# Will this change to a Trainium2 kernel pass its check?

The kernel runs 3 model parts in a row (gemma270, modernb, openelm) on the 8 cores of one Trainium2 chip. It is written with Tile and Bass and kept as a source tree under src/, which a build step joins into one file. The check builds it, runs it in the instruction-level simulator with the race detector on, and compares the outputs with a reference. The source before the change passes.

## The change

~~~diff
--- a/src/common/pipe.py
+++ b/src/common/pipe.py
@@ -1,5 +1,5 @@
 from contextlib import contextmanager
-from src.common.hw import BANK_BYTES, F32, width
+from src.common.hw import BANK_BYTES, BANK_F32, F32, width
 from src.common.order import after
 PE, DVE, ACTE = "pe", "dve", "act"
 class Pipe:
@@ -100,6 +100,13 @@
         return ins
     def pe(self, emit, reads=(), banks=()):
         return self.step(PE, emit, reads, (), banks)
+    def fill(self, tile, bank, n):
+        zeros, ident, pe = self.core.warm.operand(), self.core.tile("ident"), self.core.nc.tensor
+        def emit():
+            for _ in range(n):
+                done = pe.matmul(tile[:, 0:BANK_F32], ident[:], zeros[:], start=True, stop=True)
+            return done
+        self.pe(emit, reads=[zeros, ident], banks=[bank])
     def dve(self, emit, reads=(), writes=(), banks=(), **how):
         return self.step(DVE, emit, reads, writes, banks, **how)
     def act(self, emit, reads=(), writes=(), banks=(), **how):
--- a/src/common/warm.py
+++ b/src/common/warm.py
@@ -6,13 +6,15 @@
     def __init__(self, core):
         self.core = core
         self.zeros = None
+    def operand(self):
+        if self.zeros is None:
+            self.zeros = self.core.tile("zeros")
+            self.core.nc.vector.memset(self.zeros[:], 0.0)
+        return self.zeros
     def fill(self, last, ns):
-        core, n = self.core, round(ns / COLUMN_NS / BANK_F32)
-        if self.zeros is None:
-            self.zeros = core.tile("zeros")
-            core.nc.vector.memset(self.zeros[:], 0.0)
+        core, n, zeros = self.core, round(ns / COLUMN_NS / BANK_F32), self.operand()
         out = core.arena.bank(BANK, [BANK_F32]) if n else None
         for _ in range(n):
-            mm = core.nc.tensor.matmul(out[:, 0:BANK_F32], core.tile("ident")[:], self.zeros[:], start=True, stop=True)
+            mm = core.nc.tensor.matmul(out[:, 0:BANK_F32], core.tile("ident")[:], zeros[:], start=True, stop=True)
             after(core, mm, last)
 
--- a/src/gemma270/stretches.py
+++ b/src/gemma270/stretches.py
@@ -49,40 +49,45 @@
         att.scores(1)
         res.add_up()
         att.scores(0)
+        pipe.fill(y, 3, 4)
         att.top(1)
         res.take()
         att.shift(1)
         res.scale()
         res.rstd()
-        res.norm(), res.add()
+        res.norm()
         att.exponentials(1)
-        kv.square(), kv.scale()
+        att.normalize(1)
+        att.turn(1)
+        res.add()
+        pipe.fill(y, 3, 2)
+        kv.square()
+        att.copy(1, 0)
         att.top(0), att.shift(0)
+        att.copy(1, 1)
+        kv.scale()
+        att.exponentials(0)
         kv.add_up()
         kv.rstd()
-        att.normalize(1)
-        att.exponentials(0)
-        att.turn(1)
+        att.mix(1)
+        att.normalize(0)
+        att.turn(0)
         kv.norm()
-        att.copy(1, 0), att.copy(1, 1)
+        att.copy(0, 0), att.copy(0, 1)
         kv.project()
-        att.normalize(0)
+        att.mix(0)
         kv.key_square()
-        att.mix(1)
-        att.turn(0)
+        att.place(0, False)
         kv.key_add_up()
         kv.turn()
         kv.key_rstd()
-        att.copy(0, 0), att.copy(0, 1)
+        att.place(1, True)
         kv.combine()
-        att.mix(0)
+        out.project()
         kv.key()
         kv.value()
-        att.place(1, False), att.place(0, True)
         q.project(pipe, 0)
-        out.project()
-        q.square(pipe, 0)
-        finish(out, between=lambda: (q.project(pipe, 1), q.square(pipe, 1)))
+        finish(out, between=lambda: (q.square(pipe, 0), q.project(pipe, 1), q.square(pipe, 1)))
     return pipe.anchors, q
 def behind_a(core, i, ffn, tables=()):
     pipe, tables = Pipe(core, f"g{i}.behindA"), list(tables)
@@ -111,6 +116,7 @@
         res.take()
         att.top(4, 1), att.top(4, 2), att.shift(4)
         att.scores(3)
+        pipe.fill(ffn.bank, 3, 3)
         att.exponentials(4)
         att.top(3), att.shift(3)
         res.rstd()
@@ -131,31 +137,30 @@
         if q:
             kv.square(), kv.scale()
         att.turn(2)
+        if q:
+            kv.add_up()
+            kv.rstd()
         att.mix(3)
         att.copy(2, 0), att.copy(2, 1)
+        if q:
+            kv.norm()
+            kv.project()
+            kv.key_square()
         att.place(3, False)
-        if q:
-            kv.add_up()
         att.mix(2)
         if q:
-            kv.rstd()
-            kv.norm()
-        att.place(2, True)
-        if q:
-            kv.project()
-            kv.key_square()
-            out.project(range(1))
             kv.key_add_up()
             kv.turn()
             kv.key_rstd()
-            out.project(range(1, DIM_TILES))
+        att.place(2, True)
+        out.project()
+        if q:
             kv.combine()
             kv.key()
             kv.value()
             table(len(tables))
-            finish(out, before=lambda: q.project(pipe, 0, range(2)), between=lambda: (q.project(pipe, 0, range(2, 4)), q.square(pipe, 0)))
+            finish(out, before=lambda: q.project(pipe, 0, range(2)), between=lambda: (q.project(pipe, 0, range(2, 4)), q.square(pipe, 0), pipe.fill(two, 4, 4)))
         else:
-            out.project()
-            finish(out)
+            finish(out, between=lambda: pipe.fill(two, 4, 7))
     return pipe.anchors, q
 
~~~

## Review

The diff adds Pipe.fill, which writes a bank through pe.matmul on a tile passed by the caller. What do Pipe.step and the helpers in src/common/pipe.py order for reads, writes and banks?

~~~text
$ cat -n src/common/pipe.py | sed -n '1,80p'
1	from contextlib import contextmanager
2	from src.common.hw import BANK_BYTES, F32, width
3	from src.common.order import after
4	PE, DVE, ACTE = "pe", "dve", "act"
5	class Pipe:
6	    def __init__(self, core, name):
7	        self.core, self.name = core, name
8	        nc = core.nc
9	        self.engines = {PE: nc.tensor, DVE: nc.vector, ACTE: nc.scalar}
10	        self.sem = {e: core.tc.alloc_semaphore(f"{name}_{e}") for e in self.engines}
11	        self.count = dict.fromkeys(self.engines, 0)
12	        self.seen = {e: dict.fromkeys(self.engines, 0) for e in self.engines}
13	        self.knew = {}
14	        self.parts = {}
15	        self.bank_users = {}
16	        self.bank_tiles = {}
17	        self.used = {}
18	        self.anchors = []
19	    def bank(self, first, shape, dtype=F32):
20	        tile = self.core.arena.bank(first, shape, dtype)
21	        size = width(dtype)
22	        for n in shape:
23	            size *= n
24	        return self.adopt(tile, range(first, first + -(-size // BANK_BYTES)))
25	    def adopt(self, tile, banks):
26	        for b in banks:
27	            self.bank_tiles.setdefault(b, []).append(tile)
28	        return tile
29	    @contextmanager
30	    def section(self, func=None, behind=()):
31	        core, done = self.core, {}
32	        with core.tc.tile_critical(name=self.name, done=done) as section:
33	            if func is not None:
34	                core.act.enter(section, func)
35	            yield
36	            for tile, steps in self.used.values():
37	                for e, n in steps.items():
38	                    done.setdefault((self.sem[e], n), []).append(tile)
39	            for e, n in self.count.items():
40	                if n:
41	                    done.setdefault((self.sem[e], n), [])
42	        after(core, section, *behind)
43	        nc = core.nc
44	        self.anchors = [nc.tensor.nop(), nc.vector.nop(), nc.scalar.nop()]
45	        for x in self.anchors:
46	            after(core, x, section)
47	    def cells(self, item):
48	        tile, part = item if isinstance(item, tuple) else (item, None)
49	        mine = self.parts.setdefault(id(tile), {})
50	        cell = mine.setdefault(part, [None, {}])
51	        return tile, cell, list(mine.values()) if part is None else [cell] + ([mine[None]] if None in mine else [])
52	    def needs(self, e, reads, writes, banks):
53	        out = {}
54	        def want(f, n):
55	            if n > self.seen[e][f]:
56	                out[f] = max(out.get(f, 0), n)
57	        for x in reads:
58	            for writer, _ in self.cells(x)[2]:
59	                if writer and (writer[0] != e or e != PE):
60	                    want(*writer)
61	        for x in writes:
62	            for writer, readers in self.cells(x)[2]:
63	                for f, n in [*([writer] if writer else []), *readers.items()]:
64	                    if f != e:
65	                        want(f, n)
66	        for b in banks:
67	            for f, n in self.bank_users.get(b, {}).items():
68	                if f != e:
69	                    want(f, n)
70	        covered = lambda f, n: any(g != f and self.knew[g, m].get(f, 0) >= n for g, m in out.items())
71	        return {f: n for f, n in out.items() if not covered(f, n)}
72	    def step(self, e, emit, reads=(), writes=(), banks=(), single=True):
73	        engine = self.engines[e]
74	        needs = sorted(self.needs(e, reads, writes, banks).items())
75	        for f, n in needs:
76	            for g, m in {**self.knew[f, n], f: n}.items():
77	                self.seen[e][g] = max(self.seen[e][g], m)
78	        carried = needs.pop() if needs and single and e != PE else None
79	        for f, n in needs:
80	            engine.wait_ge(self.sem[f], n)
~~~

Those lines show waits computed from cells of reads and writes, and from bank_users of the listed banks with other engines; the end of step was not printed. Where does step attach its wait and increment, and does it record use of reads such as zeros and ident?

~~~text
$ cat -n src/common/pipe.py | sed -n '78,135p'
78	        carried = needs.pop() if needs and single and e != PE else None
79	        for f, n in needs:
80	            engine.wait_ge(self.sem[f], n)
81	        ins = emit()
82	        if carried:
83	            ins.wait_op(self.sem[carried[0]], carried[1], "sem-ge")
84	        ins.then_inc(self.sem[e], 1)
85	        n = self.count[e] = self.count[e] + 1
86	        self.knew[e, n] = {**self.seen[e], e: n}
87	        for x in reads:
88	            tile, cell, _ = self.cells(x)
89	            cell[1][e] = n
90	            self.used.setdefault(id(tile), (tile, {}))[1][e] = n
91	        for x in writes:
92	            tile, cell, cells = self.cells(x)
93	            for c in cells if not isinstance(x, tuple) else [cell]:
94	                c[0], c[1] = (e, n), {}
95	            self.used.setdefault(id(tile), (tile, {}))[1][e] = n
96	        for b in banks:
97	            self.bank_users[b] = {e: n}
98	            for tile in self.bank_tiles[b]:
99	                self.used.setdefault(id(tile), (tile, {}))[1][e] = n
100	        return ins
101	    def pe(self, emit, reads=(), banks=()):
102	        return self.step(PE, emit, reads, (), banks)
103	    def dve(self, emit, reads=(), writes=(), banks=(), **how):
104	        return self.step(DVE, emit, reads, writes, banks, **how)
105	    def act(self, emit, reads=(), writes=(), banks=(), **how):
106	        return self.step(ACTE, emit, reads, writes, banks, **how)
~~~

The diff reorders steps and adds fills on y bank 3, ffn.bank bank 3 and two bank 4 in stretches.py. Which bank does the tile y hold, and which steps stand around its fill?

~~~text
$ cat -n src/gemma270/stretches.py | sed -n '1,80p'
1	from src.common.hw import ACT
2	from src.common.pipe import Pipe
3	from src.gemma270.attend import BANK_KEYS, Attention
4	from src.gemma270.config import A, B, DIM_TILES
5	from src.gemma270.project import Output, norm_tiles
6	from src.gemma270.qkv import KeysValues, Queries
7	def finish(out, before=lambda: None, between=lambda: None):
8	    out.square()
9	    before()
10	    out.add_up()
11	    out.scale()
12	    out.rstd()
13	    between()
14	    out.norm(), out.add()
15	    out.second_square(), out.second()
16	    out.add_up()
17	    out.second_rstd()
18	def first(core):
19	    pipe = Pipe(core, "g0.first")
20	    y, one, two, mix = (pipe.bank(b, [BANK_KEYS]) for b in (3, 4, 5, 6))
21	    att = Attention(pipe, 0, A, {1: (one, 0, 4), 0: (two, 0, 5)}, (0, 1), [(mix, 0, 6), (y, 0, 3)], (y, 508, 3))
22	    out = Output(pipe, 0, A, (y, 0, 3), (two, 0, 5), norm_tiles(core, A.size))
23	    with pipe.section(ACT.Exp):
24	        att.rows()
25	        for b in (1, 0):
26	            att.begin(b)
27	        for b in (1, 0):
28	            att.exponentials(b)
29	            att.normalize(b)
30	            att.turn(b)
31	            att.copy(b, 0), att.copy(b, 1)
32	        for b in (1, 0):
33	            att.finish(b, b)
34	        out.project()
35	        finish(out)
36	    return pipe.anchors
37	def behind_b(core, i, ffn):
38	    pipe = Pipe(core, f"g{i}.behindB")
39	    sums, y, one, two, mix = (pipe.bank(b, [BANK_KEYS]) for b in (1, 3, 4, 5, 6))
40	    att = Attention(pipe, i, A, {1: (one, 0, 4), 0: (two, 0, 5)}, (0, 7), [(mix, 0, 6), (y, 0, 3)], (y, 508, 3))
41	    tiles = norm_tiles(core, B.size)
42	    res = ffn.residual(pipe, (sums, 0, 1), tiles)
43	    kv = KeysValues(pipe, i, B, (sums, 128, 1), (one, 0, 4), (ffn.bank, 0, 2), (sums, 256, 1), tiles)
44	    out = Output(pipe, i, A, (y, 0, 3), (two, 0, 5), norm_tiles(core, A.size))
45	    q = Queries(core, i, B, [(mix, 6), (one, 4)])
46	    with pipe.section(ACT.Exp):
47	        res.square()
48	        att.rows()
49	        att.scores(1)
50	        res.add_up()
51	        att.scores(0)
52	        att.top(1)
53	        res.take()
54	        att.shift(1)
55	        res.scale()
56	        res.rstd()
57	        res.norm(), res.add()
58	        att.exponentials(1)
59	        kv.square(), kv.scale()
60	        att.top(0), att.shift(0)
61	        kv.add_up()
62	        kv.rstd()
63	        att.normalize(1)
64	        att.exponentials(0)
65	        att.turn(1)
66	        kv.norm()
67	        att.copy(1, 0), att.copy(1, 1)
68	        kv.project()
69	        att.normalize(0)
70	        kv.key_square()
71	        att.mix(1)
72	        att.turn(0)
73	        kv.key_add_up()
74	        kv.turn()
75	        kv.key_rstd()
76	        att.copy(0, 0), att.copy(0, 1)
77	        kv.combine()
78	        att.mix(0)
79	        kv.key()
80	        kv.value()
~~~

Step waits for the last user of a listed bank when that is another engine, so fill is ordered, but nothing there protects the bank's contents. In behind_b y is bank 3, passed to Attention also as (y, 508, 3). What does Attention keep in y and when is it read?

~~~text
$ cat -n src/gemma270/attend.py | sed -n '1,80p'
1	from src.common.arena import view
2	from src.common.hw import ACT, ALU, AX, BF16, F32, P
3	from src.gemma270.config import A, B, EPS, HEAD
4	BANK_KEYS = 512
5	TOPS, SHIFT, TOTAL, INV = 0, 4, 5, 6
6	def key_tile(j):
7	    return (A, j) if j < A.key_tiles else (B, j - A.key_tiles)
8	class Attention:
9	    def __init__(self, pipe, i, g, score, turn, mix, sums):
10	        core = pipe.core
11	        self.pipe, self.core, self.g, self.s = pipe, core, g, f"g{i}."
12	        self.score, self.turn_banks, self.mixes, self.sums = score, turn, mix, sums
13	        self.turned = [view(pipe.bank(b, [5 * P], BF16), 5, P) for b in turn]
14	        self.p = [core.tmp("probs", [P, 1280], BF16) for _ in range(2)]
15	        self.pt = [core.tmp("turned", [P, 10, P], BF16) for _ in range(2)]
16	        self.stats = core.tmp("g_stats", [P, g.blocks, 8], F32)
17	        self.q, self.rq, self.out = (core.tile(self.s + t + g.tag) for t in ("q", "rq", "mix"))
18	        self.ident, self.mask = core.tile("ident"), core.tile("g.mask")
19	        self.order = []
20	    def keys(self, b):
21	        return 256 * (b + 1)
22	    def parts(self, b):
23	        return [(c, min(BANK_KEYS, self.keys(b) - BANK_KEYS * c)) for c in range(-(-self.keys(b) // BANK_KEYS))]
24	    def buffer(self, b):
25	        return self.order.index(b) % 2
26	    def banks(self, b):
27	        return [self.score[b][2] + c for c, _ in self.parts(b)]
28	    def scores_of(self, b, c=None):
29	        tile, at, _ = self.score[b]
30	        return tile[:, at : at + self.keys(b)] if c is None else tile[:, at + BANK_KEYS * c : at + BANK_KEYS * c + self.parts(b)[c][1]]
31	    def stat(self, b, column, n=1):
32	        return self.stats[:, b - self.g.first_block, column : column + n]
33	    def rows(self):
34	        core, nc, n = self.core, self.core.nc, self.g.blocks
35	        sq, (tile, at, bank) = core.tile(self.s + "qsq" + self.g.tag), self.sums
36	        sums, log, eps = tile[:, at : at + n], core.tmp("g_rows", [P, n], F32, 1), core.eps(HEAD * EPS)
37	        def add():
38	            for b in range(n):
39	                for e in range(2):
40	                    done = nc.tensor.matmul(sums[:, b : b + 1], sq[:, e, b].rearrange("p h q -> p (h q)"), core.tile("ones")[:, 0:1], start=e == 0, stop=e == 1)
41	            return done
42	        self.pipe.pe(add, reads=[sq, core.tile("ones")], banks=[bank])
43	        self.pipe.act(lambda: nc.scalar.activation(log[:], sums, ACT.Ln, bias=eps), reads=[core.tile("eps")], writes=[log], banks=[bank])
44	        self.pipe.act(lambda: nc.scalar.activation(self.rq[:], log[:], ACT.Exp, scale=-0.5), reads=[log], writes=[self.rq])
45	    def scores(self, b, only=None):
46	        self.order += [b] if b not in self.order else []
47	        nc, q, last = self.core.nc, self.q[:, :, b - self.g.first_block], len(self.parts(b)) - 1
48	        for c, size in self.parts(b):
49	            if only is not None and c != only:
50	                continue
51	            owner, j = key_tile(4 * c)
52	            keys, ps = self.core.tile(self.s + "keys" + owner.tag), self.scores_of(b, c)
53	            def emit():
54	                for e in range(2):
55	                    pick = keys[:, :, e, 16 * j : 16 * j + size // 8].rearrange("p r (j i) -> p j r i", i=16)
56	                    done = nc.tensor.matmul(ps, q[:, e].rearrange("p h q -> p (h q)"), pick, start=e == 0, stop=e == 1 and c < last)
57	                if c == last:
58	                    done = nc.tensor.matmul(ps[:, size - 256 : size], self.ident[:], self.mask[:], start=False, stop=True)
59	                return done
60	            self.pipe.pe(emit, reads=[self.q, keys, self.ident, self.mask], banks=[self.banks(b)[c]])
61	    def top(self, b, only=None):
62	        for c, _ in self.parts(b):
63	            if only is None or c == only:
64	                out, x = self.stat(b, TOPS + c), self.scores_of(b, c)
65	                self.pipe.dve(lambda: self.core.nc.vector.tensor_reduce(out, x, AX.X, ALU.max, negate=True), writes=[(self.stats, (b, TOPS + c))], banks=[self.banks(b)[c]])
66	    def shift(self, b):
67	        v, n, stat = self.core.nc.vector, len(self.parts(b)), lambda c: self.stat(b, c)
68	        scale = self.rq[:, b - self.g.first_block : b - self.g.first_block + 1]
69	        key = lambda c: (self.stats, (b, c))
70	        if n == 3:
71	            self.pipe.dve(lambda: v.tensor_tensor(stat(TOPS), stat(TOPS), stat(TOPS + 1), ALU.min), reads=[key(TOPS), key(TOPS + 1)], writes=[key(TOPS)])
72	        if n == 1:
73	            emit = lambda: v.tensor_tensor(stat(SHIFT), stat(TOPS), scale, ALU.mult)
74	        else:
75	            emit = lambda: v.scalar_tensor_tensor(stat(SHIFT), stat(TOPS), stat(TOPS + n - 1), scale, ALU.min, ALU.mult)
76	        self.pipe.dve(emit, reads=[key(TOPS), key(TOPS + n - 1), self.rq], writes=[key(SHIFT)])
77	    def exponentials(self, b):
78	        p, x = self.p[self.buffer(b)], self.scores_of(b)
79	        scale = self.rq[:, b - self.g.first_block : b - self.g.first_block + 1]
80	        emit = lambda: self.core.nc.scalar.activation(p[:, 0 : self.keys(b)], x, ACT.Exp, bias=self.stat(b, SHIFT), scale=scale, accum_out=self.stat(b, TOTAL))
~~~

What do behind_a and its tiles ffn.bank and two hold around the added fills?

~~~text
$ cat -n src/gemma270/stretches.py | sed -n '81,160p'
81	        att.place(1, False), att.place(0, True)
82	        q.project(pipe, 0)
83	        out.project()
84	        q.square(pipe, 0)
85	        finish(out, between=lambda: (q.project(pipe, 1), q.square(pipe, 1)))
86	    return pipe.anchors, q
87	def behind_a(core, i, ffn, tables=()):
88	    pipe, tables = Pipe(core, f"g{i}.behindA"), list(tables)
89	    wide, two = pipe.bank(0, [3 * BANK_KEYS]), pipe.bank(4, [2 * BANK_KEYS])
90	    places = {4: (wide, 0, 0), 3: (two, 0, 4), 2: (wide, 0, 0)}
91	    att = Attention(pipe, i, B, places, (6, 7), [(ffn.bank, 0, 3), (wide, 1024, 2)], (two, 1021, 5))
92	    tiles = norm_tiles(core, A.size)
93	    res = ffn.residual(pipe, (two, 768, 5), tiles)
94	    out = Output(pipe, i, B, (wide, 1024, 2), (wide, 0, 0), norm_tiles(core, B.size))
95	    if tables:
96	        kv = KeysValues(pipe, i + 1, A, (wide, 512, 1), (two, 0, 4), (two, 512, 5), (wide, 640, 1), tiles)
97	    q = Queries(core, i + 1, A, [(ffn.bank, 3)]) if tables else None
98	    def table(n):
99	        for to, x, gain, tile in tables[:n]:
100	            pipe.act(lambda: core.nc.scalar.activation(to, x, ACT.Copy, scale=gain), reads=[core.tile(t) for t in ("gains", "g.cos", "g.sin")], writes=[tile])
101	        del tables[:n]
102	    with pipe.section(ACT.Exp):
103	        res.square()
104	        att.rows()
105	        att.scores(4, 0)
106	        res.scale()
107	        res.add_up()
108	        att.scores(4, 1), att.scores(4, 2)
109	        table(4)
110	        att.top(4, 0)
111	        res.take()
112	        att.top(4, 1), att.top(4, 2), att.shift(4)
113	        att.scores(3)
114	        att.exponentials(4)
115	        att.top(3), att.shift(3)
116	        res.rstd()
117	        att.normalize(4)
118	        att.exponentials(3)
119	        att.scores(2)
120	        att.turn(4)
121	        att.top(2), att.shift(2)
122	        att.copy(4, 0), att.copy(4, 1)
123	        att.exponentials(2)
124	        att.normalize(3)
125	        res.norm(), res.add()
126	        att.mix(4)
127	        att.turn(3)
128	        att.normalize(2)
129	        att.place(4, False)
130	        att.copy(3, 0), att.copy(3, 1)
131	        if q:
132	            kv.square(), kv.scale()
133	        att.turn(2)
134	        att.mix(3)
135	        att.copy(2, 0), att.copy(2, 1)
136	        att.place(3, False)
137	        if q:
138	            kv.add_up()
139	        att.mix(2)
140	        if q:
141	            kv.rstd()
142	            kv.norm()
143	        att.place(2, True)
144	        if q:
145	            kv.project()
146	            kv.key_square()
147	            out.project(range(1))
148	            kv.key_add_up()
149	            kv.turn()
150	            kv.key_rstd()
151	            out.project(range(1, DIM_TILES))
152	            kv.combine()
153	            kv.key()
154	            kv.value()
155	            table(len(tables))
156	            finish(out, before=lambda: q.project(pipe, 0, range(2)), between=lambda: (q.project(pipe, 0, range(2, 4)), q.square(pipe, 0)))
157	        else:
158	            out.project()
159	            finish(out)
160	    return pipe.anchors, q
~~~

y columns from 508 hold the sums that only the Ln step of rows is seen to read here, and that step lists its bank; the lines after 80 are needed. Open: lost live contents of banks 3 and 4, unordered zeros memset, swapped place calls, moved kv steps. Which bank and buffer do turn, copy, mix and place use?

~~~text
$ cat -n src/gemma270/attend.py | sed -n '77,150p'
77	    def exponentials(self, b):
78	        p, x = self.p[self.buffer(b)], self.scores_of(b)
79	        scale = self.rq[:, b - self.g.first_block : b - self.g.first_block + 1]
80	        emit = lambda: self.core.nc.scalar.activation(p[:, 0 : self.keys(b)], x, ACT.Exp, bias=self.stat(b, SHIFT), scale=scale, accum_out=self.stat(b, TOTAL))
81	        self.pipe.act(emit, reads=[(self.stats, (b, SHIFT)), self.rq], writes=[p, (self.stats, (b, TOTAL))], banks=self.banks(b), single=False)
82	    def normalize(self, b):
83	        v, p = self.core.nc.vector, self.p[self.buffer(b)]
84	        self.pipe.dve(lambda: v.reciprocal(self.stat(b, INV), self.stat(b, TOTAL)), reads=[(self.stats, (b, TOTAL))], writes=[(self.stats, (b, INV))])
85	        out = p[:, 0 : self.keys(b)]
86	        self.pipe.dve(lambda: v.tensor_scalar(out, out, self.stat(b, INV), None, ALU.mult), reads=[p, (self.stats, (b, INV))], writes=[p])
87	    def halves(self, b):
88	        half = self.keys(b) // P // 2
89	        return (0, half), (half, 2 * half)
90	    def turn(self, b):
91	        p, nc = self.p[self.buffer(b)], self.core.nc
92	        for h, (lo, hi) in enumerate(self.halves(b)):
93	            def emit():
94	                for j in range(lo, hi):
95	                    done = nc.tensor.transpose(self.turned[h][:, j - lo, :], p[:, j * P : (j + 1) * P], self.ident[:])
96	                return done
97	            self.pipe.pe(emit, reads=[p, self.ident], banks=[self.turn_banks[h]])
98	    def copy(self, b, h):
99	        (lo, hi), pt, nc = self.halves(b)[h], self.pt[self.buffer(b)], self.core.nc
100	        out, x = pt[:, lo:hi, :], self.turned[h][:, 0 : hi - lo, :]
101	        step, op = (self.pipe.dve, nc.vector.tensor_copy) if h else (self.pipe.act, nc.scalar.copy)
102	        step(lambda: op(out, x), writes=[(pt, h)], banks=[self.turn_banks[h]])
103	    def mix(self, b):
104	        pt, nc = self.pt[self.buffer(b)], self.core.nc
105	        tile, at, bank = self.mixes[self.order.index(b) % len(self.mixes)]
106	        out = view(tile, 2, P, start=at)
107	        for h, (lo, hi) in enumerate(self.halves(b)):
108	            owners = {key_tile(j)[0] for j in range(lo, hi)}
109	            vals = {g: self.core.tile(self.s + "vals" + g.tag) for g in owners}
110	            def emit():
111	                for e in range(2):
112	                    for j in range(lo, hi):
113	                        g, t = key_tile(j)
114	                        done = nc.tensor.matmul(out[:, e, :], vals[g][:, t, e * P : (e + 1) * P], pt[:, j, :], start=h + e == 0 and j == lo, stop=h == 1 and j == hi - 1, skip_group_check=True)
115	                return done
116	            self.pipe.pe(emit, reads=[(pt, h), *vals.values()], banks=[bank])
117	    def place(self, b, on_dve):
118	        nc, first = self.core.nc, 32 * (b - self.g.first_block)
119	        tile, at, bank = self.mixes[self.order.index(b) % len(self.mixes)]
120	        out, x = self.out[:, :, :, first : first + 32], view(tile, 2, P, start=at).rearrange("p e (h q) -> p e h q", h=4)
121	        step, op = (self.pipe.dve, nc.vector.tensor_copy) if on_dve else (self.pipe.act, nc.scalar.copy)
122	        step(lambda: op(out, x), writes=[(self.out, b)], banks=[bank])
123	    def begin(self, b):
124	        for c, _ in self.parts(b):
125	            self.scores(b, c)
126	            self.top(b, c)
127	        self.shift(b)
128	    def finish(self, b, on_dve):
129	        self.mix(b)
130	        self.place(b, on_dve)
~~~

The section code shows steps inside tile_critical, and operand() may memset zeros there. Where over src is zeros made, warm.fill called, and behind_a, behind_b and first called?

~~~text
$ grep -rnE 'zeros|warm|Warm|behind_a|behind_b|first\(core|residual\(|\.bank = ' src
src/modernb/norm.py:8:    core.warm.fill(norms.column_sums(core, sums, xb, DIM_TILES), gap)
src/modernb/output.py:16:    to_first(core, whole, lambda r: place[r], rows[:], store)
src/modernb/project.py:11:    core.warm.fill(last, 1200)
src/modernb/ffn.py:21:    core.warm.fill(end[0], 1600)
src/schedule.py:22:        Buf("zeros", [512], BF16, "load", "end"),
src/schedule.py:83:    stretches.first(core)
src/schedule.py:84:    _, q = stretches.behind_a(core, 0, Ffn(core, 0, A), g_qkv.tables(core, 1))
src/schedule.py:92:    _, q = stretches.behind_b(core, 1, before)
src/schedule.py:98:    stretches.behind_a(core, 1, ffn)
src/common/to_first.py:9:def to_first(core, whole, place, src, then=None):
src/common/warm.py:5:class Warm:
src/common/warm.py:8:        self.zeros = None
src/common/warm.py:11:        if self.zeros is None:
src/common/warm.py:12:            self.zeros = core.tile("zeros")
src/common/warm.py:13:            core.nc.vector.memset(self.zeros[:], 0.0)
src/common/warm.py:16:            mm = core.nc.tensor.matmul(out[:, 0:BANK_F32], core.tile("ident")[:], self.zeros[:], start=True, stop=True)
src/common/core.py:2:from src.common.warm import Warm
src/common/core.py:10:        self.warm = Warm(self)
src/common/consts.py:5:    r = np.zeros((P, P), np.float32)
src/common/consts.py:13:    s = np.zeros((P, 4), np.float32)
src/common/consts.py:18:    t = np.zeros((CORES, P, 2), np.float32)
src/common/norms.py:25:    core.warm.fill(last, gap)
src/gemma270/stretches.py:18:def first(core):
src/gemma270/stretches.py:37:def behind_b(core, i, ffn):
src/gemma270/stretches.py:42:    res = ffn.residual(pipe, (sums, 0, 1), tiles)
src/gemma270/stretches.py:87:def behind_a(core, i, ffn, tables=()):
src/gemma270/stretches.py:93:    res = ffn.residual(pipe, (two, 768, 5), tiles)
src/gemma270/output.py:21:    to_first(core, whole, lambda r: place[r], rows[:].rearrange("p s f -> p (s f)"), store)
src/gemma270/project.py:85:def add_normed(core, g, ps, sums, last, first_gain, plus=None, warm=True):
src/gemma270/project.py:89:    core.warm.fill(last, 600 * warm)
src/gemma270/project.py:91:    core.warm.fill(done, 2400 * warm)
src/gemma270/ffn.py:25:    def residual(self, pipe, sums, tiles):
src/openelm/ffn.py:26:    core.warm.fill(end[0], 4000)
src/openelm/ffn.py:28:    to_first(core, parts, lambda r: parts[:, r, :], part[:])
src/openelm/attend.py:22:    core.warm.fill(last, 4600)
src/openelm/attend.py:35:    core.warm.fill(done, 600)
src/openelm/attend.py:53:    core.warm.fill(done, 800)
src/openelm/qkv.py:17:    core.warm.fill(last, 1200)
~~~

Mixes alternate by order: in behind_a mix(4) and mix(2) use ffn.bank 3; in behind_b mix(1) and mix(0) use banks 6 and 3. The grep points to gemma270/ffn.py:25 for residual. Does residual use ffn.bank?

~~~text
$ cat -n src/gemma270/ffn.py | sed -n '1,60p'
1	from src.common.gated import Gated, Step
2	from src.common.hw import ACT
3	from src.common.matmul import cols
4	from src.common.pipe import Pipe
5	from src.gemma270.config import DIM_TILES, G_M2, HIDDEN_BANKS, HIDDEN_TILES
6	from src.gemma270.project import Residual, add_normed, output_bank
7	class Ffn:
8	    def __init__(self, core, i, g, behind=(), guests=None):
9	        self.core, self.i, self.g = core, i, g
10	        self.bank, self.acc, self.sums = output_bank(core, g)
11	        s, step = f"g{i}.", g.hidden_step
12	        h, hid, r = (core.tile(s + t + g.tag) for t in ("h2", "hid", "r2"))
13	        steps = [self.step(range(t, t + step), h, hid) for t in range(0, HIDDEN_TILES, step)]
14	        pipe = Pipe(core, f"{s}ffn{g.tag}")
15	        gated = Gated(pipe, steps, g.size, HIDDEN_BANKS, hid, ACT.Gelu_apprx_tanh, h, (self.bank, g.out_bank), r)
16	        with pipe.section(gated.func, behind):
17	            gated.run(guests(pipe) if guests else ())
18	        self.end = pipe.anchors
19	    def step(self, tiles, h, hid):
20	        c, s, w = tiles[0] // 4, f"g{self.i}.", self.core.stream
21	        gate, up, down = (w[f"{s}w_{kind}{c}"] for kind in ("gate", "up", "down"))
22	        projections = [[[(x[:, k, cols(f % 4)], h[:, k, :]) for k in range(DIM_TILES)] for x in (gate, up)] for f in tiles]
23	        downs = [[(self.acc[:, o, :], down[:, f % 4, cols(o)], hid[:, f, :]) for o in range(DIM_TILES)] for f in tiles]
24	        return Step([(f, 128) for f in tiles], projections, [gate, up], downs, [down])
25	    def residual(self, pipe, sums, tiles):
26	        plus = self.core.tile(f"g{self.i}.eps2{self.g.tag}")
27	        pipe.adopt(self.bank, [self.g.out_bank])
28	        return Residual(pipe, self.g, (self.acc, self.g.out_bank), sums, G_M2 + 5 * self.i, plus, tiles)
29	    def add(self, **how):
30	        plus = self.core.tile(f"g{self.i}.eps2{self.g.tag}")
31	        add_normed(self.core, self.g, self.acc, self.sums, self.end[0], G_M2 + 5 * self.i, plus, **how)
~~~

The grep, on the source before the change, shows zeros memset at warm.py:13, in Warm.fill, and warm.fill called in gemma270/project.py:89 and 91. What do Output and the residual class in project.py read, in which bank, in square, take, norm, add and second?

~~~text
$ cat -n src/gemma270/project.py | sed -n '1,80p'
1	from src.common import norms
2	from src.common.arena import view
3	from src.common.hw import ACT, ALU, BF16, F32, P
4	from src.common.matmul import chain, cols
5	from src.gemma270.config import DIM, DIM_TILES, EPS, G_A2, G_M
6	def output_bank(core, g):
7	    n = g.size
8	    bank = core.arena.bank(g.out_bank, [DIM_TILES * n])
9	    own = g.sum_bank == g.out_bank
10	    return bank, view(bank, DIM_TILES, n), bank[:, DIM_TILES * n : (DIM_TILES + 1) * n] if own else None
11	def norm_tiles(core, n):
12	    shape = [P, DIM_TILES, n]
13	    return core.tmp("sq", shape, BF16), core.tmp("work_a", shape, F32), core.tmp("rstd_ln", [P, n], F32), core.tmp("rstd", [P, n], F32)
14	class Norm:
15	    def __init__(self, pipe, g, sums, tiles):
16	        core = pipe.core
17	        self.pipe, self.core, self.nc, self.g = pipe, core, core.nc, g
18	        self.sq, self.z, self.log, self.r = tiles
19	        self.shape = [P, DIM_TILES, g.size]
20	        self.sum_view, self.sum_bank = sums[0][:, sums[1] : sums[1] + g.size], sums[2]
21	        self.gains, self.ones = core.tile("gains"), core.tile("ones")
22	    def squares(self, x, reads=(), banks=()):
23	        self.pipe.act(lambda: self.nc.scalar.activation(self.sq[:], x, ACT.Square), reads=reads, writes=[self.sq], banks=banks)
24	    def add_up(self):
25	        def emit():
26	            for k in range(DIM_TILES):
27	                done = self.nc.tensor.matmul(self.sum_view, self.ones[:], self.sq[:, k, :], start=k == 0, stop=k == DIM_TILES - 1)
28	            return done
29	        self.pipe.pe(emit, reads=[self.sq, self.ones], banks=[self.sum_bank])
30	    def times(self, out, tile, x, first_gain, reads=(), banks=()):
31	        emit = lambda: self.nc.vector.tensor_tensor(out, x, self.core.gain_block(first_gain, DIM_TILES, self.g.size), ALU.mult)
32	        self.pipe.dve(emit, reads=[self.gains, *reads], writes=[tile], banks=banks)
33	    def factors(self, out=None):
34	        act, out, eps = self.nc.scalar, self.r if out is None else out, self.core.eps(DIM * EPS)
35	        self.pipe.act(lambda: act.activation(self.log[:], self.sum_view, ACT.Ln, bias=eps), reads=[self.core.tile("eps")], writes=[self.log], banks=[self.sum_bank])
36	        self.pipe.act(lambda: act.activation(out[:], self.log[:], ACT.Exp, scale=-0.5), reads=[self.log], writes=[out])
37	    def scaled(self, out):
38	        emit = lambda: self.nc.vector.tensor_tensor(out[:], self.z[:], self.r[:].unsqueeze(1).to_broadcast(self.shape), ALU.mult)
39	        self.pipe.dve(emit, reads=[self.z, self.r], writes=[out])
40	class Residual(Norm):
41	    def __init__(self, pipe, g, y, sums, first_gain, plus, tiles):
42	        super().__init__(pipe, g, sums, tiles)
43	        (self.y, self.bank), self.first_gain, self.plus = y, first_gain, plus
44	        self.x = self.core.tile("g.x" + g.tag)
45	    def square(self):
46	        self.squares(self.y, banks=[self.bank])
47	    def scale(self):
48	        self.times(self.z[:], self.z, self.y, self.first_gain, banks=[self.bank])
49	    def take(self):
50	        emit = lambda: self.nc.vector.tensor_tensor(self.log[:], self.sum_view, self.plus[:], ALU.add)
51	        self.pipe.dve(emit, reads=[self.plus], writes=[self.log], banks=[self.sum_bank])
52	    def rstd(self):
53	        if self.plus is None:
54	            return self.factors()
55	        act = self.nc.scalar
56	        self.pipe.act(lambda: act.activation(self.log[:], self.log[:], ACT.Ln), reads=[self.log], writes=[self.log])
57	        self.pipe.act(lambda: act.activation(self.r[:], self.log[:], ACT.Exp, scale=-0.5), reads=[self.log], writes=[self.r])
58	    def norm(self):
59	        self.scaled(self.z)
60	    def add(self):
61	        self.pipe.dve(lambda: self.nc.vector.tensor_tensor(self.x[:], self.x[:], self.z[:], ALU.add), reads=[self.x, self.z], writes=[self.x])
62	class Output(Residual):
63	    def __init__(self, pipe, i, g, y, sums, tiles):
64	        view_of = view(y[0], DIM_TILES, g.size, start=y[1])
65	        super().__init__(pipe, g, (view_of, y[2]), sums, G_A2 + 5 * i, None, tiles)
66	        s = f"g{i}."
67	        self.second_gain, self.weight = G_M + 5 * i, self.core.stream[s + "w_o"]
68	        self.mix, self.h, self.r2, self.eps2 = (self.core.tile(s + t + g.tag) for t in ("mix", "h2", "r2", "eps2"))
69	    def project(self, tiles=range(DIM_TILES)):
70	        def emit():
71	            for o in tiles:
72	                done = chain(self.core, self.y[:, o, :], [(self.weight[:, 2 * a + e, cols(o)], self.mix[:, e, a, :]) for a in range(4) for e in range(2)])
73	            return done
74	        self.pipe.pe(emit, reads=[self.mix, self.weight], banks=[self.bank])
75	    def add_normed(self):
76	        self.square(), self.add_up(), self.scale(), self.rstd(), self.norm(), self.add()
77	    def second(self):
78	        self.times(self.h[:], self.h, self.x[:], self.second_gain, reads=[self.x])
79	    def second_square(self):
80	        self.squares(self.x[:], reads=[self.x])
~~~

The grep places the calls of first, behind_a and behind_b in schedule.py:83-98; whether zeros was set before them is open. What runs ahead of these calls?

~~~text
$ cat -n src/schedule.py | sed -n '36,105p'
36	    core.act.want("Exp")
37	    consts.make(core)
38	    g_load.key_positions(core)
39	    x, turn = g_load.loads(core)
40	    stream, nc = core.stream, core.nc
41	    gains = core.tile("gain_rows"), core.tile("gain_rows2")
42	    stream.aside(nc.scalar, "gains", gains[0], consts.gain_pieces(0, g_config.early_gains(core.ins)))
43	    rows = g_config.late_gains(core.ins) + m_config.gain_rows(core.ins) + o_config.gain_rows(core.ins)
44	    stream.aside(nc.scalar, "late_gains", gains[1], consts.gain_pieces(18, rows))
45	    consts.where(core)
46	    for name, load in (("angles", m_load.loads(core)), ("tables", consts.table_load(core)), ("mine", consts.mine_load(core))):
47	        stream.aside(nc.gpsimd, name, *load)
48	    weights = g_plan.weights(core.ins, 0)
49	    stream.queue([x, weights[0], turn, *weights[1:]])
50	    g_load.x_to_columns(core)
51	    consts.gain_columns(core, gains[0], 0, 18)
52	    root = 640.0**0.5
53	    scale_gains(core, [(g_config.G_A, 10, root, root), (g_config.G_KN, 4, 16.0, 0.0)])
54	    g_load.turns_to_columns(core)
55	def late_gains(core):
56	    consts.gain_columns(core, core.tile("gain_rows2"), 18, 88)
57	    root = 640.0**0.5
58	    scale_gains(core, [(g_config.G_A2, 30, root, root), (m_config.G_A, 24, 768.0**0.5, 0.0), (o_config.G_M, 12, 1536.0**0.5, 0.0), (o_config.G_KN, 1, 8.0, 0.0)])
59	def late_tables(core):
60	    consts.unpack_tables(core)
61	    m_load.key_positions(core)
62	    m_load.to_columns(core)
63	    m_load.mask(core)
64	def gemma(core):
65	    ex = g_qkv.exchange(core, 0)
66	    g_qkv.fill_tables(core, g_qkv.tables(core, 0, "k"))
67	    g_qkv.keys_values(core, 0, A, ex)
68	    sent, matmul = g_qkv.keys_values(core, 0, B, ex)
69	    ex.close()
70	    core.stream.queue([*g_plan.weights(core.ins, 1), *m_plan.weights(core.ins), o_plan.cache(core)[0]])
71	    g_qkv.fill_tables(core, g_qkv.tables(core, 0, "q"))
72	    with behind(core, matmul), as_written(core, "PE"):
73	        _, turned = g_qkv.queries(core, 0, A)
74	        last = g_qkv.queries(core, 0, B)
75	    core.stream.release("g0.w_k", "g0.w_v", "g0.w_q")
76	    with behind(core, turned, sent):
77	        g_load.mask(core)
78	    with behind(core, *last, sent):
79	        late_gains(core)
80	        late_tables(core)
81	    return second_layer(core, *first_layer(core))
82	def first_layer(core):
83	    stretches.first(core)
84	    _, q = stretches.behind_a(core, 0, Ffn(core, 0, A), g_qkv.tables(core, 1))
85	    ex = g_qkv.exchange(core, 1)
86	    g_qkv.send(core, 1, A, ex)
87	    core.stream.release("g0.w_o")
88	    ffn = Ffn(core, 0, B, guests=lambda pipe: q.guests(pipe, [0]))
89	    core.stream.release(*g_plan.gated_weights(0))
90	    return ffn, ex
91	def second_layer(core, before, ex):
92	    _, q = stretches.behind_b(core, 1, before)
93	    g_qkv.send(core, 1, B, ex)
94	    ex.close()
95	    core.stream.hold(core.tile("g1.keysB"), core.tile("g1.valsB"))
96	    core.stream.release("g1.w_k", "g1.w_v", "g1.w_q")
97	    ffn = Ffn(core, 1, A, guests=lambda pipe: q.guests(pipe, [0, 1]))
98	    stretches.behind_a(core, 1, ffn)
99	    m_qkv.take(core, A, core.nc.gpsimd)
100	    for name in ("m.q", "o.q"):
101	        core.nc.gpsimd.memset(core.tile(name)[:], 0.0)
102	    ex = m_qkv.exchange(core)
103	    core.stream.release("g1.w_o")
104	    ffn = Ffn(core, 1, B)
105	    core.stream.release(*g_plan.gated_weights(1))
~~~

Residual reads the ffn bank in square and scale, both ahead of the bank 3 fill in behind_a; take reads the sum bank. schedule.py:64-84 shows keys_values and queries before the stretches. Do these reach Warm before any section, how wide is arena.bank's tile, and which banks do A and B own?

~~~text
$ grep -rnE '\bgap\b|norms\.[a-z_]+\(|def bank|psum|PSUM|BANK_F32|^A\b|^A,|^B\b|out_bank|Group\(' src
src/modernb/norm.py:4:def layer_norm(core, out, x, xb, first_gain, banks, gap=1600):
src/modernb/norm.py:8:    core.warm.fill(norms.column_sums(core, sums, xb, DIM_TILES), gap)
src/modernb/norm.py:12:    return norms.rms_scale(core, out, c, core.gain_block(first_gain, DIM_TILES, n), sums, DIM, EPS, gap)
src/modernb/plan.py:13:        Buf("m.gap", [512], F32, "late", "late"),
src/modernb/load.py:20:    pos, gap, out = core.tile("m.key_pos"), core.tile("m.gap"), core.tile("m.mask")
src/modernb/load.py:21:    nc.vector.tensor_scalar(gap[:], pos[:], core.tile("where")[:, 1:2], None, ALU.subtract)
src/modernb/load.py:22:    nc.vector.scalar_tensor_tensor(gap[:], gap[:], -1.0, gap[:], ALU.mult, ALU.max)
src/modernb/load.py:23:    nc.vector.tensor_scalar(out[:], gap[:], float(WINDOW), NEG, ALU.is_gt, ALU.mult)
src/common/warm.py:1:from src.common.hw import BANK_F32
src/common/warm.py:10:        core, n = self.core, round(ns / COLUMN_NS / BANK_F32)
src/common/warm.py:14:        out = core.arena.bank(BANK, [BANK_F32]) if n else None
src/common/warm.py:16:            mm = core.nc.tensor.matmul(out[:, 0:BANK_F32], core.tile("ident")[:], self.zeros[:], start=True, stop=True)
src/common/arena.py:1:from src.common.hw import BANK_BYTES, BANK_F32, BF16, F32, P, width
src/common/arena.py:36:        self.psum = stack.enter_context(tc.psum_pool(name="banks", bufs=1))
src/common/arena.py:55:    def bank(self, first, shape, dtype=F32, parts=P):
src/common/arena.py:62:        whole = self.psum.tile([P, banks * BANK_F32 * 4 // width(dtype)], dtype, name=f"b{first}_{self.count}", tag=f"b{first}_{self.count}", offset=first * BANK_BYTES)
src/common/pipe.py:19:    def bank(self, first, shape, dtype=F32):
src/common/gated.py:15:        self.source, self.out_bank, self.r, self.n = source, out[1], r, n
src/common/gated.py:24:    def bank(self, t):
src/common/gated.py:66:        self.pipe.pe(emit, reads=[(self.hid, t), *s.down_weights], banks=[self.out_bank])
src/common/norms.py:23:def rms(core, sums, x, shape, n, eps, gap=0):
src/common/norms.py:25:    core.warm.fill(last, gap)
src/common/norms.py:27:def rms_scale(core, out, x, gains, sums, n, eps, gap=1200):
src/common/norms.py:31:    r = rms(core, sums, x[:], shape, n, eps, gap)
src/common/hw.py:8:BANK_F32 = 512
src/gemma270/config.py:17:        self.out_bank, self.sum_bank, self.query_banks = banks["out"], banks["sums"], banks["queries"]
src/gemma270/config.py:18:A = Group("A", 0, 64, 4, out=3, sums=3, queries=(6,))
src/gemma270/config.py:19:B = Group("B", 64, 96, 2, out=2, sums=1, queries=(6, 2))
src/gemma270/project.py:8:    bank = core.arena.bank(g.out_bank, [DIM_TILES * n])
src/gemma270/project.py:9:    own = g.sum_bank == g.out_bank
src/gemma270/project.py:90:    done = norms.column_sums(core, sums, norms.squares(core, ps, [DIM_TILES, n]), DIM_TILES)
src/gemma270/project.py:94:    r = norms.rstd(core, sums, DIM, EPS, plus=plus)
src/gemma270/ffn.py:15:        gated = Gated(pipe, steps, g.size, HIDDEN_BANKS, hid, ACT.Gelu_apprx_tanh, h, (self.bank, g.out_bank), r)
src/gemma270/ffn.py:27:        pipe.adopt(self.bank, [self.g.out_bank])
src/gemma270/ffn.py:28:        return Residual(pipe, self.g, (self.acc, self.g.out_bank), sums, G_M2 + 5 * self.i, plus, tiles)
src/gemma270/attend.py:26:    def banks(self, b):
src/gemma270/qkv.py:21:def keys_values(core, i, g, ex, gap=1200):
src/gemma270/qkv.py:26:        norms.rms_scale(core, h[:], x, core.gain_block(G_A + 5 * i, DIM_TILES, n), core.arena.bank(g.sum_bank, [n])[:, 0:n], DIM, EPS, gap)
src/gemma270/qkv.py:33:        norm_sums = norms.column_sums(core, sums, norms.squares(core, ps, [2, n]), 2)
src/gemma270/qkv.py:34:        r = norms.rstd(core, sums, HEAD, EPS)
(45 lines in all)
~~~

The diff also moves kv steps and the first q.square call across others, and stretches.py:6 imports both classes from qkv. Which banks and tiles do the KeysValues steps there list?

~~~text
$ cat -n src/gemma270/qkv.py | sed -n '1,80p'
1	from src.common import norms, rope
2	from src.common.arena import view
3	from src.common.exchange import Exchange
4	from src.common.hw import ACT, ALU, F32, P
5	from src.common.matmul import chain, cols, project
6	from src.common.order import as_written
7	from src.gemma270.config import DIM, DIM_TILES, EPS, G_A, G_KN, G_QN, GROUPS, HEAD, KEY_BANK, VALUE_BANK
8	from src.gemma270.project import Norm
9	def tables(core, i, kinds="kq"):
10	    s, out = f"g{i}.", []
11	    for kind in kinds:
12	        first = G_KN if kind == "k" else G_QN
13	        lo, hi = core.gain(first + 2 * i), core.gain(first + 2 * i + 1)
14	        out += rope.pair_tables(core.tile(f"{s}{kind}c"), core.tile(f"{s}{kind}s"), core.tile("g.cos")[:], core.tile("g.sin")[:], lo, hi)
15	    return out
16	def fill_tables(core, entries):
17	    for out, x, gain, _ in entries:
18	        core.nc.scalar.activation(out, x, ACT.Copy, scale=gain)
19	def exchange(core, i):
20	    return Exchange(core, [core.tile(f"g{i}.{t}{g.tag}") for g in GROUPS for t in ("keys", "vals")], 4)
21	def keys_values(core, i, g, ex, gap=1200):
22	    s, n, w = f"g{i}.", g.size, core.stream
23	    x, h, k, v = (core.tile(t + g.tag) for t in ("g.x", s + "h", s + "k", s + "v"))
24	    all_keys, all_vals = core.tile(s + "keys" + g.tag), core.tile(s + "vals" + g.tag)
25	    with as_written(core, "PE"):
26	        norms.rms_scale(core, h[:], x, core.gain_block(G_A + 5 * i, DIM_TILES, n), core.arena.bank(g.sum_bank, [n])[:, 0:n], DIM, EPS, gap)
27	        ps = view(core.arena.bank(KEY_BANK, [2 * n]), 2, n)
28	        for e in range(2):
29	            project(core, ps[:, e, :], w[s + "w_k"], cols(e), h, DIM_TILES)
30	        ps_v = core.arena.bank(VALUE_BANK, [256])
31	        chain(core, ps_v[0:n, 0:256], [(h[:, d, :], w[s + "w_v"][:, d, :]) for d in range(DIM_TILES)])
32	        sums = core.arena.bank(g.sum_bank, [n])[:, 0:n]
33	        norm_sums = norms.column_sums(core, sums, norms.squares(core, ps, [2, n]), 2)
34	        r = norms.rstd(core, sums, HEAD, EPS)
35	        c, sn = (core.tile(f"{s}k{t}")[:, :, g.cols] for t in "cs")
36	        rope.turn_key(core, k, ps, c, sn, r, n)
37	        ex.gather(all_keys[:].rearrange("p r e n -> p r (e n)"), k[:].rearrange("p e n -> p (e n)"), "R p f -> S p R f", all_keys)
38	        core.nc.scalar.copy(v[:], ps_v[0:n, 0:256])
39	        return ex.gather(all_vals[:], v[:], "R (j i) e -> S (R i) j e", all_vals, i=16), norm_sums
40	class KeysValues(Norm):
41	    def __init__(self, pipe, i, g, sums, key, value, key_sums, tiles):
42	        super().__init__(pipe, g, sums, tiles)
43	        core, s, n = self.core, f"g{i}.", g.size
44	        self.first_gain = G_A + 5 * i
45	        self.x, self.h, self.k, self.v = (core.tile(t + g.tag) for t in ("g.x", s + "h", s + "k", s + "v"))
46	        self.weights = core.stream[s + "w_k"], core.stream[s + "w_v"]
47	        self.key_view, self.key_bank = view(key[0], 2, n, start=key[1]), key[2]
48	        self.value_view, self.value_bank = value[0][0:n, value[1] : value[1] + HEAD], value[2]
49	        self.key_sum_view, self.key_sum_bank = key_sums[0][:, key_sums[1] : key_sums[1] + n], key_sums[2]
50	        self.tables = core.tile(s + "kc"), core.tile(s + "ks")
51	        self.a, self.b = core.tmp("work_b", [P, 2, n], F32), core.tmp("work_b", [P, 2, n], F32)
52	    def square(self):
53	        self.squares(self.x[:], reads=[self.x])
54	    def scale(self):
55	        self.times(self.z[:], self.z, self.x[:], self.first_gain, reads=[self.x])
56	    def rstd(self):
57	        self.factors()
58	    def norm(self):
59	        self.scaled(self.h)
60	    def project(self):
61	        def keys():
62	            for e in range(2):
63	                done = project(self.core, self.key_view[:, e, :], self.weights[0], cols(e), self.h, DIM_TILES)
64	            return done
65	        values = lambda: chain(self.core, self.value_view, [(self.h[:, d, :], self.weights[1][:, d, :]) for d in range(DIM_TILES)])
66	        self.pipe.pe(keys, reads=[self.h, self.weights[0]], banks=[self.key_bank])
67	        self.pipe.pe(values, reads=[self.h, self.weights[1]], banks=[self.value_bank])
68	    def key_square(self):
69	        sq = self.sq[:, 0:2, :]
70	        self.pipe.act(lambda: self.nc.scalar.activation(sq, self.key_view, ACT.Square), writes=[self.sq], banks=[self.key_bank])
71	    def key_add_up(self):
72	        def emit():
73	            for e in range(2):
74	                done = self.nc.tensor.matmul(self.key_sum_view, self.ones[:], self.sq[:, e, :], start=e == 0, stop=e == 1)
75	            return done
76	        self.pipe.pe(emit, reads=[self.sq, self.ones], banks=[self.key_sum_bank])
77	    def key_rstd(self):
78	        act, eps = self.nc.scalar, self.core.eps(HEAD * EPS)
79	        self.pipe.act(lambda: act.activation(self.log[:], self.key_sum_view, ACT.Ln, bias=eps), reads=[self.core.tile("eps")], writes=[self.log], banks=[self.key_sum_bank])
80	        self.pipe.act(lambda: act.activation(self.r[:], self.log[:], ACT.Exp, scale=-0.5), reads=[self.log], writes=[self.r])
~~~

The lines show whole-bank tiles (arena.py:62), out banks 3 for A and 2 for B, and keys_values reaching Warm through norms.rms_scale with gap 1200. The rest of qkv.py, with kv.turn, kv.combine and q.square, was not printed and stays open. Does the changed kernel pass?

## Verdict

1. The change adds dummy matmuls on banks 3 and 4 and moves attention, kv and query steps.
2. Order: pipe.py:66-69 makes each step wait for the last user of its banks on another engine; each such user waited likewise (72-97). PE fill therefore follows earlier readers. Waits name steps already emitted, so these reorders form no cycle inside a pipe.
3. Contents carry most weight. In behind_b, y's sums at 508 are read by Ln in rows (attend.py:43), before both fills; mix(0) writes bank 3 later with start. The ffn bank is 2 there (config.py:19). In behind_a, ffn.bank is 3; residual reads it in square and scale (project.py:45-48), ahead of the fill; norm and take do not read it. mix(4) restarts it later.
4. Bank 4 is filled after kv.value and exponentials(3); out uses banks 2 and 0, q uses 3.
5. Width: arena.py:62 allocates whole banks, so columns 0:512 exist.
6. zeros: keys_values (qkv.py:26, schedule.py:67) calls rms_scale, norms.py:25 and Warm before stretches.first, so the memset is likely outside the sections of the stretches.
7. Swapped place: mix(1) holds bank 6 and mix(0) bank 3; out.project writes bank 3 after both, and q.project writes bank 6 later. turn(0) follows both copies of block 1.
8. Open: kv.turn, kv.combine, kv.key, kv.value and q.square were not read; their mutual order is kept, and they likely list their banks. These are weighed as small.

Forecast: passes.

## The check

~~~text
tile_stack_gemma270_modernb_openelm.py: 46 modules, 2173 lines
Relative error of output 0 in the simulator: 5.278e-03
Relative error of output 1 in the simulator: 6.064e-03
Relative error of output 2 in the simulator: 6.653e-03
1 passed
~~~

## What the pass rests on

The check passed, so the steps left unread did not break it; it does not show why. The printed lines point to banks=[bank] in Pipe.fill, which makes PE wait for readers on ACT and DVE. Does the race detector report a bank once this list is gone?

In behind_b, rows reads the sums in y, bank 3, with Ln on ACT, and the fill overwrites columns 0:512. The earlier PE steps before the fill wait at most for res.square, which stands before Ln on ACT. Without the bank list nothing orders the fill after Ln. The kernel should fail with a data race in PSUM.

~~~diff
--- a/src/common/pipe.py
+++ b/src/common/pipe.py
@@ -106,7 +106,7 @@
             for _ in range(n):
                 done = pe.matmul(tile[:, 0:BANK_F32], ident[:], zeros[:], start=True, stop=True)
             return done
-        self.pe(emit, reads=[zeros, ident], banks=[bank])
+        self.pe(emit, reads=[zeros, ident])
     def dve(self, emit, reads=(), writes=(), banks=(), **how):
         return self.step(DVE, emit, reads, writes, banks, **how)
     def act(self, emit, reads=(), writes=(), banks=(), **how):
~~~

Data race: the race detector should report a fill matmul on PE against an ACT or DVE access to the same PSUM bank, in bank 4 in behind_a or in bank 3 in behind_b.

~~~text
tile_stack_gemma270_modernb_openelm.py: 46 modules, 2173 lines
E   concourse.bass_interp.WorkerRaceCondition: Worker process crashed during simulation: 1 (exit code 1), 2 (exit code 1), 3 (exit code 1), 4 (exit code 1), 5 (exit code 1), 6 (exit code 1), 7 (exit code 1), 8 (exit code 1)
E   Worker 1 raised bass_rust.PsumBankConflict: PSUM bank conflict (core 0): PE WRITE(b3_40_1896) and the earlier Activation READ(b3_40_1896) both use PSUM bank 3, partitions 0-31, and nothing orders them: the earlier instruction is Activation instruction #114 and engine PE is only synchronized with Activation instructions through #113. Two engines may not access one 2048-byte PSUM bank within the same 32-partition quadrant at the same time, reads included and whether or not their bytes overlap (here partitions 0-127 on Activation and 0-127 on PE): the bank is one single-ported RAM per partition and the hardware does not arbitrate. On trn2 the NEFF runs to completion and NRT reports TRAINIUM_NC_ERROR_TYPE_PSUM_COLLISION (NRT_EXEC_COMPLETED_WITH_ERR, code 1004), a colliding read can return corrupted data and a colliding Activation or DVE write is mostly dropped; measured for every pairing of a PE write, an Activation read or write and a DVE read or write in one block, clean across quadrants and across banks. Order the two with a semaphore wait, or put them on different banks. (neuron-
E   Prior Instruction I-1936 : ACT Activation wait:S[g1.behindB_pe]>=1 out=[dt.float32@g_rows_1931_set:[[2, 128], [1, 2]]] in=[dt.float32@b3_40_1896_set+508:[[512, 128], [1, 2]], dt.float32@a_eps_333_set+1:[[8, 128], [1, 1]], 1, 0] func=ActivationFunctionType.Ln  update:S[g1.behindB_act]++1 layer=timed_kernel
E   Current Instruction I-1950 :  PE Matmult out=[dt.float32@b3_40_1896_set:[[512, 128], [1, 512]]] in=[dt.bfloat16@a_zeros_325_set:[[512, 128], [1, 512]], dt.bfloat16@a_ident_108_set:[[128, 128], [1, 128]]] start_tensor_calc=True stop_tensor_calc=True tile_size=(128, 128) tile_position=(0, 0)  layer=timed_kernel
E   Prior READ AP: PhysicalAccessPattern(ap=[[512, 128], [1, 2]], offset=508, dtype=dt.float32, dynamic_ap_info=None, memref='b3_40_1896', memsetref='b3_40_1896_set', shape_register=None, bass_ap=None)
E   Current WRITE AP: PhysicalAccessPattern(ap=[[512, 128], [1, 512]], offset=0, dtype=dt.float32, dynamic_ap_info=None, memref='b3_40_1896', memsetref='b3_40_1896_set', shape_register=None, bass_ap=None)
E   Prior Instruction Traceback:
E     File "test_sim_stack_gemma270_modernb_openelm.py", line 1161, in test_tile_stack_gemma270_modernb_openelm
E       _rtest()
E     File "test_sim_stack_gemma270_modernb_openelm.py", line 867, in test_tile_stack_gemma270_modernb_openelm
E       _ret = tile_stack_gemma270_modernb_openelm_kernel(tc, ins, outs)
E     File "src/main.py:12, in tile_stack_gemma270_modernb_openelm_kernel
E       schedule__run(tc, stack, ins, outs)
E     File "src/schedule.py:151, in schedule__run
E       ex = schedule__gemma(core)
E     File "src/schedule.py:81, in schedule__gemma
E       return schedule__second_layer(core, *schedule__first_layer(core))
E     File "src/schedule.py:92, in schedule__second_layer
E       _, q = gemma270_stretches__behind_b(core, 1, before)
E     File "src/gemma270/stretches.py:48, in gemma270_stretches__behind_b
E       att.rows()
E     File "src/gemma270/attend.py:43, in rows
E       self.pipe.act(lambda: nc.scalar.activation(log[:], sums, common_hw__ACT.Ln, bias=eps), reads=[core.tile("eps")], writes=[log], banks=[bank])
E     File "src/common/pipe.py:113, in act
E       return self.step(common_pipe__ACTE, emit, reads, writes, banks, **how)
E     File "src/common/pipe.py:81, in step
E       ins = emit()
E     File "src/gemma270/attend.py:43, in <lambda>
E       self.pipe.act(lambda: nc.scalar.activation(log[:], sums, common_hw__ACT.Ln, bias=eps), reads=[core.tile("eps")], writes=[log], banks=[bank])
E   Current Instruction Traceback:
E     File "test_sim_stack_gemma270_modernb_openelm.py", line 1161, in test_tile_stack_gemma270_modernb_openelm
E       _rtest()
E     File "test_sim_stack_gemma270_modernb_openelm.py", line 867, in test_tile_stack_gemma270_modernb_openelm
E       _ret = tile_stack_gemma270_modernb_openelm_kernel(tc, ins, outs)
E     File "src/main.py:12, in tile_stack_gemma270_modernb_openelm_kernel
E       schedule__run(tc, stack, ins, outs)
E     File "src/schedule.py:151, in schedule__run
E       ex = schedule__gemma(core)
E     File "src/schedule.py:81, in schedule__gemma
E       return schedule__second_layer(core, *schedule__first_layer(core))
...
E       ins = emit()
E     File "src/common/pipe.py:107, in emit
E       done = pe.matmul(tile[:, 0:common_hw__BANK_F32], ident[:], zeros[:], start=True, stop=True)
E   (The other workers' errors are in this exception's `raised`, and on stderr.)
1 failed
~~~

## Why

The first added fill in behind_b is ordered by banks=[bank] in Pipe.fill (src/common/pipe.py): through bank_users, step makes PE wait for the bank's last user when that is another engine and an earlier wait of PE does not already cover it. In behind_b, rows reads columns 508 and 509 of y, bank 3, with Ln on ACT, and the fill overwrites columns 0:512. With the bank list gone, the run failed with WorkerRaceCondition and PsumBankConflict: PE was synchronized with Activation instructions through #113, and Ln was #114. That bears out the wait for this fill; the runs isolate neither the fills in behind_a nor the moved attention, kv and query steps. That no fill destroys values still needed rests on emission order, which the try left alone. In behind_b, PE writes to bank 3 after Ln held where their steps listed the bank, and the fill that did not list it failed.

Read before the verdict: src/common/pipe.py:1-80, src/common/pipe.py:78-135, src/gemma270/stretches.py:1-80, src/gemma270/attend.py:1-80, src/gemma270/stretches.py:81-160, src/gemma270/attend.py:77-150, src/gemma270/ffn.py:1-60, src/gemma270/project.py:1-80, src/schedule.py:36-105, src/gemma270/qkv.py:1-80.
